# Will this change to a Trainium2 kernel pass its check?

The kernel runs 3 model parts in a row (f5, fnetb, gmlpl) on the 8 cores of one Trainium2 chip. It is written with Tile and Bass and kept as a source tree under src/, which a build step joins into one file. The check builds it, runs it in the instruction-level simulator with the race detector on, and compares the outputs with a reference. The source before the change passes.

## The change

~~~diff
--- a/src/fnetb/ffn.py
+++ b/src/fnetb/ffn.py
@@ -1,51 +1,74 @@
-from src.common import bias
-from src.common.ctx import ACT
+from src.common.ctx import ACT, ALU
 from src.common.pe import accumulate, seed, transpose
+from src.fnetb import norm, rank
 from src.fnetb.config import HALF, KD, KH, OWN, W_DOWN, W_UP
 CUTS = ((0, 8), (8, KH))
-def enter(k):
+def enter(k, n, z):
+    nc, z16, half = k.nc, k["fb.z16"], HALF // 2
+    nc.scalar.copy(out=z16[:, :half], in_=z[:, :half])
+    nc.vector.tensor_copy(out=z16[:, half:], in_=z[:, half:])
     tr = k.arena.bank("fb.x1T")[:, 0, :].rearrange("p (k t) -> p k t", t=128)
     for c in range(3):
-        transpose(k, tr[:, c, :], k["fb.xa"][:, 128 * c : 128 * c + 128])
-    out = k["fb.x1T"][:].rearrange("p (h c) t -> p h c t", h=2)
-    k.nc.vector.tensor_copy(out=out, in_=tr[:, :3, :].rearrange("p c (h t) -> p h c t", h=2))
+        transpose(k, tr[:, c, :], z16[:, 128 * c : 128 * c + 128])
+    nc.vector.bn_stats(out=k["fb.stat"][:, 0:6], in_=z)
+    for t in range(KD):
+        src, out, gain = tr[:, t % 3, OWN * (t // 3) : OWN * (t // 3) + OWN], k["fb.x1T"][:, t, :], rank.gain(k, n, t)
+        if t % 3 == 0:
+            nc.scalar.activation(out=out, in_=src, func=ACT.Copy, scale=gain)
+        else:
+            nc.vector.tensor_scalar_mul(out, src, gain)
     k.exchange.to_partner([(k["fb.y1T"][:], k["fb.x1T"][:])])
-def up(k, n, x, bank, cut):
+def at(bank, m):
+    first = OWN * (m % CUTS[0][1])
+    return bank[:, 0, first : first + OWN]
+def up(k, n, x, bank, tiles):
+    for m in tiles:
+        pairs = [(W_UP[n].view(k, t, 128 * m, 128), x[:, t, :]) for t in range(KD)]
+        accumulate(k, at(bank, m), pairs, start=m % CUTS[0][1] == 0, stop=False)
+def close(k, n, rows, scale, hid, bank, cut):
     for m in range(*cut):
-        out = bank[:, 0, OWN * (m - cut[0]) : OWN * (m - cut[0]) + OWN]
-        pairs = [(W_UP[n].view(k, t, 128 * m, 128), x[:, t, :]) for t in range(KD)]
-        last = accumulate(k, out, [bias.column(k, f"fb.up{n}", OWN, 128 * m)] + pairs)
-    return last
-def bend(k, hid, bank, cut):
-    src = bank[:, 0, : OWN * (cut[1] - cut[0])].rearrange("p (m t) -> p m t", t=OWN)
-    return k.tables.activate(hid[:, slice(*cut), :], src, ACT.Gelu_apprx_tanh)
+        k.nc.tensor.matmul(at(bank, m), lhsT=k[f"fb.rank{n}"][:, 128 * m : 128 * m + 128], rhs=rows, start=False, stop=m == cut[1] - 1)
+    count = cut[1] - cut[0]
+    shape = [128, count, OWN]
+    pre, src = (x.rearrange("p (m t) -> p m t", t=OWN) for x in (k["fb.pre"][:, : OWN * count], bank[:, 0, : OWN * count]))
+    k.nc.vector.tensor_tensor(out=pre, in0=src, in1=scale.unsqueeze(1).broadcast_to(shape), op=ALU.mult)
+    k.tables.activate(hid[:, slice(*cut), :], pre, ACT.Gelu_apprx_tanh)
 def down(k, n, hid, bank, tiles, ours=False):
     for t in tiles:
         for h in range(2):
-            done = k.nc.tensor.matmul(
-                bank[64 * h : 64 * h + 64, 0, :HALF], lhsT=hid[:, t, :], rhs=W_DOWN[n].view(k, t, HALF * h, HALF), start=t == 0 and not ours, stop=t == KH - 1 and not ours
+            k.nc.tensor.matmul(
+                bank[64 * h : 64 * h + 64, 0, :HALF], lhsT=hid[:, t, :], rhs=W_DOWN[n].view(k, t, HALF * h, HALF),
+                start=t == 0 and not ours, stop=t == KH - 1 and not ours,
             )
-    return done
-def theirs(k, n):
-    pipe, banks, total = k.pipe, [k.arena.bank("fb.hid", 2 + i) for i in range(2)], k.arena.bank("fb.theirs")
-    tiles = [k["fb.y1T"], k["fb.hidU"], k["c.idb"], k["c.bias"], *W_UP[n].tiles_of(k), *W_DOWN[n].tiles_of(k), *banks, total]
-    with pipe.section(tiles):
-        ready = []
-        for bank, cut in zip(banks, CUTS):
-            pipe.wait("act", pipe.mark("pe", up(k, n, k["fb.y1T"], bank, cut)))
-            ready.append(pipe.mark("act", bend(k, k["fb.hidU"], bank, cut)))
-        k.tables.swap(ACT.Sqrt)
-        for mark, cut in zip(ready, CUTS):
-            pipe.wait("pe", mark)
-            last = down(k, n, k["fb.hidU"], total, range(*cut))
-        pipe.mark("pe", last)
-    return total
-def run(k, n, residual):
-    for i, cut in enumerate(CUTS):
-        bank = k.arena.bank("fb.hid", i)
-        up(k, n, k["fb.x1T"], bank, cut)
-        bend(k, k["fb.hidT"], bank, cut)
-    total, give, nc = theirs(k, n), k["fb.give"], k.nc
+def run(k, n, z, send, fill):
+    nc, st, small = k.nc, k["fb.stat"], k.arena.bank("fb.small")[:, 0, :]
+    banks, mine, yours = [k.arena.bank("fb.hid", i) for i in range(4)], k["fb.x1T"], k["fb.y1T"]
+    enter(k, n, z)
+    up(k, n, mine, banks[0], range(0, 2))
+    ps = norm.meet(k)
+    up(k, n, mine, banks[0], range(2, 8))
+    sd, rs = norm.deviation(k, ps), st[:, 13:14]
+    k.tables.swap(ACT.Gelu_apprx_tanh)
+    rank.collect(k, ps[:, 0:1], sd, rs)
+    up(k, n, mine, banks[1], range(8, KH))
+    up(k, n, yours, banks[2], range(0, 3))
+    rank.turn(k, small)
+    send()
+    up(k, n, yours, banks[2], range(3, 5))
+    scale = rank.scales(k, small, k["fb.rows"][:], 0)
+    for bank, cut in zip(banks[:2], CUTS):
+        close(k, n, k["fb.rows"][:], scale, k["fb.hidT"], bank, cut)
+    norm.apply(k, z, ps, f"a{n}", rs, (k["fb.res"][:], k["fb.bb"][:, n, :]))
+    up(k, n, yours, banks[2], range(5, 8))
+    up(k, n, yours, banks[3], range(8, KH))
+    scale = rank.scales(k, small, k["fb.rowsP"][:], 1)
+    for bank, cut in zip(banks[2:], CUTS):
+        close(k, n, k["fb.rowsP"][:], scale, k["fb.hidU"], bank, cut)
+    residual = norm.split(k, "fb.res", k["fb.res"])
+    k.tables.swap(ACT.Sqrt)
+    fill()
+    total, give = k.arena.bank("fb.theirs"), k["fb.give"]
+    down(k, n, k["fb.hidU"], total, range(KH))
     for copy, cut in ((nc.scalar.copy, slice(0, 160)), (nc.vector.tensor_copy, slice(160, HALF))):
         copy(out=give[:, cut], in_=total[:, 0, cut])
     k.exchange.to_partner([(k["fb.take"][:], give[:])])
--- a/src/fnetb/norm.py
+++ b/src/fnetb/norm.py
@@ -1,24 +1,33 @@
 from src.common.ctx import ACT, ALU
-from src.common.norm import moments
 from src.common.pe import warm
-def run(k, name, z, out16, out32=None, shift=None):
-    nc, st = k.nc, k["fb.stat"]
-    moments(k, st[:, 6:8], st[:, 0:6].unsqueeze(1), [z])
-    ps = k.arena.bank("fb.moments")[:, 0, :]
+def meet(k):
+    nc, st, ps = k.nc, k["fb.stat"], k.arena.bank("fb.moments")[:, 0, :]
+    nc.vector.bn_aggr(out=st[:, 6:8], in_=st[:, 0:6].unsqueeze(1))
     nc.tensor.matmul(ps[:, 0:2], lhsT=k["c.avg"][:], rhs=st[:, 6:8], start=True, stop=True)
     nc.tensor.matmul(ps[:, 2:3], lhsT=k["c.dif"][:], rhs=st[:, 6:7], start=True, stop=True)
-    warm(k, 1.1, "fb.warm2")
+    return ps
+def deviation(k, ps):
+    nc, st = k.nc, k["fb.stat"]
     nc.scalar.activation(out=st[:, 11:12], in_=ps[:, 2:3], func=ACT.Square)
     nc.vector.tensor_scalar(out=st[:, 10:11], in0=ps[:, 1:2], scalar1=k["c.eps"][:, 0:1], scalar2=None, op0=ALU.add)
     k.tables.activate(st[:, 12:13], st[:, 11:12], ACT.Sqrt, bias=st[:, 10:11])
-    if name[0] == "a":
-        k.tables.swap(ACT.Gelu_apprx_tanh)
-    xg = k["fb.xg"]
-    nc.vector.scalar_tensor_tensor(out=xg[:], in0=z, scalar=ps[:, 0:1], in1=k[f"fb.g_{name}"][:], op0=ALU.subtract, op1=ALU.mult)
-    nc.vector.reciprocal(out=st[:, 12:13], in_=st[:, 12:13])
-    for out, add in ((out16, k[f"fb.b_{name}"][:]), (out32, shift)):
-        if out is not None:
-            nc.vector.scalar_tensor_tensor(out=out, in0=xg[:], scalar=st[:, 12:13], in1=add, op0=ALU.mult, op1=ALU.add)
+    return st[:, 12:13]
+def apply(k, z, ps, name, rs, *outs):
+    vector, xg = k.nc.vector, k["fb.xg"]
+    vector.scalar_tensor_tensor(out=xg[:], in0=z, scalar=ps[:, 0:1], in1=k[f"fb.g_{name}"][:], op0=ALU.subtract, op1=ALU.mult)
+    rs = rs() if callable(rs) else rs
+    for out, shift in outs:
+        vector.scalar_tensor_tensor(out=out, in0=xg[:], scalar=rs, in1=shift, op0=ALU.mult, op1=ALU.add)
+def second(k, n, z, *outs):
+    nc, st, name = k.nc, k["fb.stat"], f"b{n}"
+    nc.vector.bn_stats(out=st[:, 0:6], in_=z)
+    ps = meet(k)
+    warm(k, 1.1, "fb.warm2")
+    sd = deviation(k, ps)
+    def rs():
+        nc.vector.reciprocal(out=sd, in_=sd)
+        return sd
+    apply(k, z, ps, name, rs, *((out, k[f"fb.b_{name}"][:] if shift is None else shift) for out, shift in outs))
 def split(k, name, x, high=None):
     if high is None:
         high = k[f"{name}h"]
--- a/src/fnetb/plan.py
+++ b/src/fnetb/plan.py
@@ -1,5 +1,5 @@
 from src.common.arena import BF16, F32, Banks, Slot
-from src.fnetb.config import HALF, KD, KH, NORMS, OWN, W_COS, W_DOWN, W_SIN, W_UP
+from src.fnetb.config import HALF, HH, KD, KH, NORMS, OWN, W_COS, W_DOWN, W_SIN, W_UP
 SLOTS = [
     *W_COS.slots("f5.attend", "fb.mix1"),
     *W_SIN.slots("f5.attend", "fb.mix1"),
@@ -20,7 +20,20 @@
     Slot("fb.ab", (128, KD, 128), BF16, "fb.mix0", "fb.mix1"),
     Slot("fb.stat", (128, 16), F32, "fb.mix0", "fb.down1"),
     Slot("fb.xg", (128, HALF), F32, "fb.mix0", "fb.down1"),
-    Slot("fb.xa", (128, HALF), BF16, "fb.mix0", "fb.down1"),
+    Slot("fb.z16", (128, HALF), BF16, "fb.mix0", "fb.mix1"),
+    Slot("fb.arows", (4 * KD, 128), BF16, "f5.proj", "f5.hand"),
+    Slot("fb.acols", (128, 4 * KD), F32, "f5.hand", "fb.mix1"),
+    Slot("fb.mixed", (128, 2, KD, 8), BF16, "f5.hand", "fb.mix1"),
+    Slot("fb.pick", (128, 2, 8), BF16, "f5.hand", "fb.mix1"),
+    Slot("fb.mask", (8, 1), F32, "f5.front", "fb.mix1"),
+    Slot("fb.sel", (8, 128), BF16, "f5.front", "fb.up1"),
+    Slot("fb.high", (8, 512), BF16, "f5.hand", "fb.mix1"),
+    *[Slot(f"fb.rank{n}", (8, HH), BF16, first, f"fb.up{n}") for n, first in ((0, "f5.hand"), (1, "fb.mix1"))],
+    Slot("fb.s", (128, 8), BF16, "fb.mix0", "fb.up1"),
+    Slot("fb.rows", (8, OWN), BF16, "fb.mix0", "fb.up1"),
+    Slot("fb.rowsP", (8, OWN), BF16, "f5.hand", "fb.up1"),
+    Slot("fb.scales", (128, 2, OWN), F32, "fb.mix0", "fb.up1"),
+    Slot("fb.pre", (128, 512), F32, "fb.up0", "fb.up1"),
     Slot("fb.res", (128, HALF), F32, "fb.mix0", "fb.down1"),
     Slot("fb.bb", (128, 2, HALF), F32, "f5.proj", "fb.down1"),
     Slot("fb.x1T", (128, KD, OWN), BF16, "fb.mix0", "fb.up1"),
@@ -42,6 +55,9 @@
     "fb.warm2": Banks((7,)),
     "fb.x1T": Banks((6,), 1, BF16),
     "fb.hid": Banks((0, 1, 2, 7)),
+    "fb.acols": Banks((6,)),
+    "fb.rank": Banks((5, 6)),
+    "fb.small": Banks((6,)),
     "fb.ours": Banks((3,)),
     "fb.theirs": Banks((4,)),
 }
--- /dev/null
+++ b/src/fnetb/rank.py
@@ -0,0 +1,60 @@
+from src.common import bias
+from src.common.consts import band
+from src.common.ctx import ALU
+from src.common.pe import accumulate
+from src.common.rows import columns, load_rows
+from src.fnetb.config import HH, KD, OWN, W_UP
+N = 8
+def constants(k):
+    pool, mask, sel = k.nc.gpsimd, k["fb.mask"], k["fb.sel"]
+    pool.memset(mask[:], 0.0)
+    band(k.nc, mask[:], 4, -1.0)
+    pool.memset(sel[:], 1.0)
+    for base, rise in ((-5, 1), (6, -1)):
+        pool.affine_select(out=sel[:], in_=sel[:], compare_op=ALU.is_ge, fill=0.0, base=base, pattern=[[0, 128]], channel_multiplier=rise)
+def load(k):
+    for n in range(2):
+        for i, name in enumerate("gb"):
+            load_rows(k, k["fb.arows"], [(KD * (2 * n + i), k.ins[f"fnetb_{name}_a{n}"][:])], k.nc.sync)
+def gain(k, n, t):
+    at = 2 * KD * n + t
+    return k["fb.acols"][:, at : at + 1]
+def vectors(k):
+    vector, cols, mixed, pick = k.nc.vector, k["fb.acols"], k["fb.mixed"], k["fb.pick"]
+    columns(k, cols, k["fb.arows"], 4 * KD, "fb.acols")
+    vector.memset(mixed[:], 0.0)
+    vector.memset(pick[:], 0.0)
+    for n in range(2):
+        for i, (first, count) in enumerate(((0, 2), (2, 3))):
+            at = KD * (2 * n + i)
+            vector.tensor_copy(out=mixed[:, n, :, first : first + count], in_=cols[:, at : at + KD].unsqueeze(2).broadcast_to([128, KD, count]))
+        row = bias.ROWS[f"fb.up{n}"][0]
+        vector.tensor_copy(out=pick[:, n, 2:5], in_=k["c.idb"][:, row : row + 1].broadcast_to([128, 3]))
+def sums(k, n):
+    at, rank = bias.ROWS[f"fb.up{n}"][1], k[f"fb.rank{n}"]
+    for q in range(HH // 512):
+        ps, cut = k.arena.bank("fb.rank", q)[:N, 0, :], slice(512 * q, 512 * q + 512)
+        pairs = [(k["fb.mixed"][:, n, t, :], W_UP[n].view(k, t, 512 * q, 512)) for t in range(KD)]
+        accumulate(k, ps, [(k["fb.pick"][:, n, :], k["c.bias"][:, at + 512 * q : at + 512 * q + 512])] + pairs)
+        k.nc.scalar.copy(out=k["fb.high"][:], in_=ps)
+        k.nc.vector.scalar_tensor_tensor(out=rank[:, cut], in0=k["fb.high"][:], scalar=k["fb.mask"][:, 0:1], in1=ps, op0=ALU.mult, op1=ALU.add)
+def collect(k, mean, sd, rs):
+    vector, s = k.nc.vector, k["fb.s"]
+    vector.tensor_scalar_mul(s[:, 0:1], mean, -1.0)
+    vector.scalar_tensor_tensor(out=s[:, 1:2], in0=mean, scalar=-1.0, in1=s[:, 0:1], op0=ALU.mult, op1=ALU.subtract)
+    vector.tensor_copy(out=s[:, 2:5:2], in_=sd.broadcast_to([128, 2]))
+    vector.tensor_tensor(out=s[:, 3:4], in0=sd, in1=s[:, 2:3], op=ALU.subtract)
+    vector.reciprocal(out=rs, in_=sd)
+    vector.tensor_copy(out=s[:, 5:6], in_=rs)
+    vector.tensor_tensor(out=s[:, 6:7], in0=rs, in1=s[:, 5:6], op=ALU.subtract)
+    vector.memset(s[:, 7:8], 0.0)
+def turn(k, ps):
+    k.nc.tensor.matmul(ps[:N, 0:OWN], lhsT=k["fb.s"][0:OWN, :], rhs=k["c.idb"][0:OWN, 0:OWN], start=True, stop=True)
+    k.nc.vector.tensor_copy(out=k["fb.rows"][:], in_=ps[:N, 0:OWN])
+    k.exchange.to_partner([(k["fb.rowsP"][:], k["fb.rows"][:])])
+def scales(k, ps, rows, i):
+    at = ps[:, OWN * (1 + i) : OWN * (2 + i)]
+    k.nc.tensor.matmul(at, lhsT=k["fb.sel"][:], rhs=rows, start=True, stop=True)
+    k.nc.scalar.copy(out=k["fb.scales"][:, i, :], in_=at)
+    return k["fb.scales"][:, i, :]
+
--- a/src/gmlpl/inner.py
+++ b/src/gmlpl/inner.py
@@ -13,7 +13,7 @@
                 out=out[:, t, :], in0=w.view(k, t, 0, CH), scalar=column(k, "g_a0", t), in1=extra[:], op0=ALU.mult, op1=ALU.add
             )
         else:
-            vector.tensor_scalar_mul(out[:, t, :], w.view(k, t, 0, CH), column(k, "g_a0", t))
+            k.nc.scalar.activation(out=out[:, t, :], in_=w.view(k, t, 0, CH), func=ACT.Copy, scale=column(k, "g_a0", t))
 def prepare_v(k):
     nc, shift = k.nc, k["g.shift"]
     total, rest = (k.arena.bank("g.rows", i)[:, 0, :CH] for i in range(2))
--- a/src/schedule.py
+++ b/src/schedule.py
@@ -10,6 +10,7 @@
 from src.fnetb import load as fb_load
 from src.fnetb import mix as fb_mix
 from src.fnetb import norm as fb_norm
+from src.fnetb import rank
 from src.fnetb import plan as fb_plan
 from src.gmlpl import inner, outer, position
 from src.gmlpl import load as g_load
@@ -18,7 +19,7 @@
 ORDER += [f"fb.{stage}{n}" for n in range(2) for stage in ("mix", "up", "down")] + ["g.in", "g.out", "end"]
 SLOTS = consts.SLOTS + bias.SLOTS + stream.SLOTS + plan.SLOTS + fb_plan.SLOTS + g_plan.SLOTS
 BANKS = plan.BANKS | fb_plan.BANKS | g_plan.BANKS
-TAIL = ("fb.y1T", "f5.low", "fb.take", "g.x", "g.bns", "fb.out", "g.parts", "g.out")
+TAIL = ("fb.y1T", "fb.rowsP", "f5.low", "fb.take", "g.x", "g.bns", "fb.out", "g.parts", "g.out")
 ENGINES = {getattr(mybir.EngineType, name) for name in ("PE", "Activation", "DVE", "Pool", "SP")}
 def run(k):
     with k.tc.sbuf_pool(name="arena", bufs=1) as sbuf, k.tc.psum_pool(name="banks", bufs=1) as psum:
@@ -36,6 +37,7 @@
     front.run(k)
     load.second(k)
     proj.split(k)
+    rank.constants(k)
     qkv.run(k, BankRing(k.arena, "f5.ring"))
     load.biases(k)
     load.small(k)
@@ -49,6 +51,7 @@
     fb_load.up(k, 0, (2,))
     fb_load.down(k, 0)
     fb_load.vectors(k)
+    rank.load(k)
     g_load.small(k)
     k.exchange.ready(*(k[name][:] for name in ("f5.g2T", "f5.take", "fb.x0")), sends=5)
     proj.keep(k, 0, proj.gate(k, 0))
@@ -60,11 +63,12 @@
     fb_load.up(k, 1, (0, 1))
     fb_hand.enter(k)
     k.stream.pause(arrived=k["fb.x0"][0:1, 0, 0:1])
-    k.exchange.ready(*(k[name][:] for name in ("fb.y1T", "f5.side", "fb.take", "fb.x1")), sends=5)
+    k.exchange.ready(*(k[name][:] for name in ("fb.y1T", "fb.rowsP", "f5.side", "fb.take", "fb.x1")), sends=6)
+    rank.vectors(k)
     fb_mix.prepare(k)
+    rank.sums(k, 0)
     fb_load.spread(k, 0)
     position.vectors(k)
-    warm(k, 1.2, "fb.warm")
 def fnetb(k):
     own = [k["fb.first"]]
     for n in range(2):
@@ -77,29 +81,24 @@
         else:
             fb_load.down(k, 1, (4, 5))
             g_load.half(k, "u")
-        fb_norm.run(k, f"a{n}", z, k["fb.xa"][:], k["fb.res"][:], k["fb.bb"][:, n, :])
-        fb_ffn.enter(k)
-        residual = fb_norm.split(k, "fb.res", k["fb.res"])
-        hand.send_low(k) if n else hand.send_side(k)
         k.stream.pause(arrived=k["fb.y1T"][0:1, 0, 0:1])
         hand.store_next(k) if n else fb_load.down(k, 1, (2, 3))
-        inner.fold(k, "u" if n else "v")
-        z = fb_ffn.run(k, n, residual)
+        z = fb_ffn.run(k, n, z, lambda: (hand.send_low if n else hand.send_side)(k), lambda: inner.fold(k, "u" if n else "v"))
         if n == 0:
-            fb_norm.run(k, "b0", z, k["fb.x2"][:], k["fb.own"][:], k["fb.b_b0"][:])
+            fb_norm.second(k, 0, z, (k["fb.x2"][:], None), (k["fb.own"][:], None))
             fb_hand.again(k)
             own = fb_norm.split(k, "fb.own", k["fb.own"], k["fb.x2"])
             k.stream.pause(arrived=k["fb.x1"][0:1, 0, 0:1])
-            k.exchange.ready(*(k[name][:] for name in TAIL), sends=10)
-            inner.prepare_v(k)
+            k.exchange.ready(*(k[name][:] for name in TAIL), sends=11)
+            rank.sums(k, 1)
             fb_load.spread(k, 1)
-            warm(k, 1.5, "fb.warm")
         else:
-            fb_norm.run(k, "b1", z, k["fb.x2"][:])
+            fb_norm.second(k, 1, z, (k["fb.x2"][:], None))
             fb_hand.leave(k)
             k.stream.pause(arrived=k["g.x"][0:1, 0, 0:1])
             g_load.out(k)
             hand.store(k)
+            inner.prepare_v(k)
             inner.prepare_u(k)
             position.prepare(k)
             position.added(k)
~~~

## Review

The diff adds a send of fb.rows into fb.rowsP in rank.turn and raises two sends counts in src/schedule.py to 6 and 11. Where are to_partner, ready and the stream pause defined and called over src, and which lines hold their counts?

~~~text
$ grep -rnE 'to_partner|exchange\.|sends|pause\(|def ready' src
src/gmlpl/inner.py:61:    k.exchange.gather([(k["g.bns"][:], k["g.bn"][:], "R p j s -> S p j R s")])
src/gmlpl/outer.py:35:            k.exchange.scatter([(k["g.parts"][:, :, j, :], part[:, j, :], "R p (S c) -> S p R c")])
src/gmlpl/outer.py:48:        k.exchange.to_root([out[:, j, :]], [(lambda rank, j=j: out[:, j, 128 * rank : 128 * rank + 128], out[:, j, 0:128])], own=False)
src/gmlpl/outer.py:50:        k.exchange.store([(store[:, j, :], out[:, j, :])])
src/schedule.py:34:    k.exchange.ready(k["f5.modrows"][:])
src/schedule.py:48:    k.stream.pause(k.exchange.last)
src/schedule.py:53:    k.exchange.ready(*(k[name][:] for name in ("f5.g2T", "f5.take", "fb.x0")), sends=5)
src/schedule.py:59:    k.stream.pause(arrived=k["f5.g2T"][0:1, 0, 0:1])
src/schedule.py:62:    k.stream.pause(arrived=k["fb.x0"][0:1, 0, 0:1])
src/schedule.py:63:    k.exchange.ready(*(k[name][:] for name in ("fb.y1T", "f5.side", "fb.take", "fb.x1")), sends=5)
src/schedule.py:84:        k.stream.pause(arrived=k["fb.y1T"][0:1, 0, 0:1])
src/schedule.py:92:            k.stream.pause(arrived=k["fb.x1"][0:1, 0, 0:1])
src/schedule.py:93:            k.exchange.ready(*(k[name][:] for name in TAIL), sends=10)
src/schedule.py:100:            k.stream.pause(arrived=k["g.x"][0:1, 0, 0:1])
src/schedule.py:110:    k.stream.pause(arrived=k["g.bns"][0:1, 0, 0, 0:1].bitcast(BF16))
src/common/stream.py:16:    def pause(self, sent=None, arrived=None):
src/common/exchange.py:17:    def ready(self, *outs, sends=1):
src/common/exchange.py:18:        self.block = self.tc.collective(replica_groups=ALL, shared_outs=list(outs), sems=sends)
src/common/exchange.py:38:    def to_partner(self, parts):
src/fnetb/hand.py:6:        k.exchange.gather([(k["fb.x0"][:, :, cut], y[0:64, cut], BY_TOKEN)], i=16)
src/fnetb/hand.py:12:        k.exchange.gather([(out, k["fb.x2"][64 * h : 64 * h + 64, :], BY_TOKEN)], i=16)
src/fnetb/hand.py:15:    k.exchange.gather([(k["g.x"][:, :, 384 * h : 384 * h + 384], x2[64 * h + 32 : 64 * h + 64, :], BY_TOKEN) for h in range(2)], i=16)
src/fnetb/hand.py:22:    k.exchange.to_root([out[:]], parts)
src/fnetb/hand.py:25:    k.exchange.store([(out[:, 2:4, :], k["g.x"][:]), (out[:, 0:2, :], k["fb.out"][:])])
src/fnetb/ffn.py:12:    k.exchange.to_partner([(k["fb.y1T"][:], k["fb.x1T"][:])])
src/fnetb/ffn.py:51:    k.exchange.to_partner([(k["fb.take"][:], give[:])])
src/f5/hand.py:2:    k.exchange.store([(k.outs[0].rearrange("(j p) c -> p j c", p=128)[:, 2:6, 0:768], k["fb.x0"][:])])
src/f5/hand.py:5:    k.exchange.to_root([side[:]], [(lambda r, j=j: side[16 * r : 16 * r + 16, j, :], y[16 * j : 16 * j + 16, 768:1024]) for j in range(4)])
src/f5/hand.py:8:    k.exchange.to_root([low[:]], [(lambda r, j=j: low[16 * r : 16 * r + 16, j, :], y[64 + 16 * j : 80 + 16 * j, :]) for j in range(2)])
src/f5/hand.py:11:    k.exchange.store([(out[:, 2:6, 768:1024], k["f5.side"][:]), (out[:, 0:2, :], k["f5.low"][:])])
src/f5/front.py:29:    k.stream.pause(k.exchange.last)
src/f5/front.py:30:    k.exchange.ready(k["f5.all"][:])
src/f5/mod.py:21:    k.exchange.gather([(k["f5.modrows"][:], k["f5.modrow"][:], "R p (i c) -> S (R i p) c")], i=6)
src/f5/ffn.py:37:    k.exchange.to_partner([(k["f5.g2T"][:], k["f5.h2T"][:])])
src/f5/ffn.py:49:        k.exchange.to_partner([(take[:, cut], give[:, cut])])
src/f5/attend.py:123:    k.exchange.scatter([(k["f5.all"][:], k["f5.mix"][:], "R p (S t) -> S p R t")])
~~~

The grep showed the places of ready, to_partner and pause but not what sems counts. It lists src/common/exchange.py:17 and 38. What does to_partner take, semaphore and queue, and what does the ready count stand for?

~~~text
$ cat -n src/common/exchange.py | sed -n '1,75p'
1	import concourse.bass as bass
2	from concourse import mybir
3	from concourse.replica_groups import CoreAddress, get_dma_mask_from_physical, logical_to_physical_core_id
4	from src.common.ctx import CORES
5	from src.common.order import until
6	ALL = [list(range(CORES))]
7	ROOT = 0
8	def rank_of(arm):
9	    return arm.logical % CORES
10	def route(arm, rank):
11	    target = logical_to_physical_core_id(arm.logical - rank_of(arm) + rank, arm.node_id_4)
12	    at = CoreAddress.from_physical(target)
13	    return dict(pid=at.pnc, routing_id=at.rid, dma_engine_mask=get_dma_mask_from_physical(arm.pa.phys, target))
14	class Exchange:
15	    def __init__(self, tc):
16	        self.tc, self.block, self.cc, self.sent, self.last = tc, None, None, 0, None
17	    def ready(self, *outs, sends=1):
18	        self.block = self.tc.collective(replica_groups=ALL, shared_outs=list(outs), sems=sends)
19	        self.cc, self.sent = self.block.__enter__(), 0
20	    def _send(self, parts, how, sizes, behind=None):
21	        got, inc = self.cc.sems[self.sent], 0
22	        for out, mine, pattern in parts:
23	            inc += self.cc.remote_dma_broadcast_einops(out, mine, remote_sem=got, sizes=sizes, **{how: pattern})
24	            if behind is not None:
25	                until(self, self.cc.last_trigger.ins, behind)
26	        self.last = self.cc.last_trigger
27	        self.cc.wait_inc(got, inc, acquire=[out for out, _, _ in parts])
28	        self._next()
29	    def _next(self):
30	        self.sent += 1
31	        if self.sent == len(self.cc.sems):
32	            self.block.__exit__(None, None, None)
33	    def gather(self, parts, behind=None, **sizes):
34	        self._send(parts, "repeat", sizes, behind)
35	    def arms(self, *engines):
36	        for arm in self.tc.SwitchCoreId([getattr(mybir.EngineType, e) for e in engines], n=128):
37	            yield arm, rank_of(arm)
38	    def to_partner(self, parts):
39	        got = self.cc.sems[self.sent]
40	        for arm, rank in self.arms("Pool"):
41	            how = route(arm, rank ^ 1)
42	            assert how["dma_engine_mask"] == 0xFFFF
43	            to = dict(rid=how["routing_id"], pnc=how["pid"], write_sem=got.sem)
44	            pieces = [([bass.Src(mine)], [bass.Dst(out, **to)]) for out, mine in parts]
45	            self.cc.remote_dma_fused([bass.RemoteDMATransfer(dma_engine_mask=0xFFFF, pieces=pieces)])
46	        self.cc.wait_inc(got, 16, acquire=[out for out, _ in parts])
47	        self._next()
48	    def to_root(self, outs, parts, own=True):
49	        got = self.cc.sems[self.sent]
50	        for arm, rank in self.arms("Pool"):
51	            how = route(arm, ROOT)
52	            if own or rank != ROOT:
53	                to = dict(rid=how["routing_id"], pnc=how["pid"], write_sem=got.sem)
54	                pieces = [([bass.Src(mine)], [bass.Dst(view(rank), **to)]) for view, mine in parts]
55	                self.cc.remote_dma_fused([bass.RemoteDMATransfer(dma_engine_mask=how["dma_engine_mask"], pieces=pieces)])
56	            if rank == ROOT:
57	                base, node = arm.logical - rank, arm.node_id_4
58	                cores = [logical_to_physical_core_id(base + r, node) for r in range(CORES) if own or r != ROOT]
59	                self.cc.wait_inc(got, sum(get_dma_mask_from_physical(c, arm.pa.phys).bit_count() for c in cores), acquire=list(outs))
60	        self._next()
61	    def store(self, parts):
62	        for _, rank in self.arms("SP"):
63	            for out, in_ in parts if rank == ROOT else ():
64	                self.tc.nc.sync.dma_start(out=out, in_=in_)
65	    def scatter(self, parts, **sizes):
66	        self._send(parts, "rearrange", sizes)
~~~

The same grep shows pause defined at src/common/stream.py:16 and called with k["fb.y1T"] at src/schedule.py:84, which the diff now runs ahead of the send in fb_ffn.run. What does pause block, and on what queue?

~~~text
$ cat -n src/common/stream.py | sed -n '1,70p'
1	from src.common.arena import BF16, Slot
2	from src.common.order import until
3	RING = 10
4	SLOTS = [Slot("c.tick", (1, 16), BF16, "start", "end")]
5	class Stream:
6	    def __init__(self, k):
7	        self.k, self.turn = k, 0
8	        self.sems = [k.tc.alloc_semaphore(f"load{i}") for i in range(RING)]
9	    def load(self, slot, parts, queue=None):
10	        queue = queue or self.k.nc.sync
11	        sem = self.sems[self.turn % RING]
12	        self.turn += 1
13	        with self.k.tc.tile_critical(done={(sem, 16 * len(parts)): [self.k[slot]]}):
14	            for out, in_ in parts:
15	                queue.dma_start(out=out, in_=in_).then_inc(sem, 16)
16	    def pause(self, sent=None, arrived=None):
17	        source = self.k["c.zero"][0:1, 0:1] if arrived is None else arrived
18	        tick = self.k.nc.sync.dma_start(out=self.k["c.tick"][:, 0 : source.free_size()], in_=source)
19	        if sent is not None:
20	            until(self.k, tick.ins, sent)
~~~

The diff edits src/schedule.py, and the grep shows the pauses there. In what order did exchanges, pauses, loads and ffn stages stand before the change, and how do the sends of each ready add up?

~~~text
$ cat -n src/schedule.py | sed -n '14,93p'
14	from src.gmlpl import inner, outer, position
15	from src.gmlpl import load as g_load
16	from src.gmlpl import plan as g_plan
17	ORDER = ["start", "f5.front", "f5.qkv", "f5.attend", "f5.proj", "f5.up", "f5.down", "f5.hand"]
18	ORDER += [f"fb.{stage}{n}" for n in range(2) for stage in ("mix", "up", "down")] + ["g.in", "g.out", "end"]
19	SLOTS = consts.SLOTS + bias.SLOTS + stream.SLOTS + plan.SLOTS + fb_plan.SLOTS + g_plan.SLOTS
20	BANKS = plan.BANKS | fb_plan.BANKS | g_plan.BANKS
21	TAIL = ("fb.y1T", "f5.low", "fb.take", "g.x", "g.bns", "fb.out", "g.parts", "g.out")
22	ENGINES = {getattr(mybir.EngineType, name) for name in ("PE", "Activation", "DVE", "Pool", "SP")}
23	def run(k):
24	    with k.tc.sbuf_pool(name="arena", bufs=1) as sbuf, k.tc.psum_pool(name="banks", bufs=1) as psum:
25	        k.arena = Arena(sbuf, psum, SLOTS, BANKS, ORDER)
26	        k.exchange, k.stream, k.tables, k.pipe = Exchange(k.tc), stream.Stream(k), Tables(k), pipeline.Pipeline(k)
27	        with k.tc.manual_schedule(engines=ENGINES):
28	            f5(k)
29	            fnetb(k)
30	            gmlpl(k)
31	def f5(k):
32	    consts.identity(k)
33	    load.first(k)
34	    k.exchange.ready(k["f5.modrows"][:])
35	    bias.clear(k)
36	    front.run(k)
37	    load.second(k)
38	    proj.split(k)
39	    qkv.run(k, BankRing(k.arena, "f5.ring"))
40	    load.biases(k)
41	    load.small(k)
42	    fb_load.biases(k)
43	    g_load.biases(k)
44	    fb_load.rows(k)
45	    fb_load.fourier(k)
46	    fb_load.up(k, 0, (0, 1))
47	    attend.run(k)
48	    k.stream.pause(k.exchange.last)
49	    fb_load.up(k, 0, (2,))
50	    fb_load.down(k, 0)
51	    fb_load.vectors(k)
52	    g_load.small(k)
53	    k.exchange.ready(*(k[name][:] for name in ("f5.g2T", "f5.take", "fb.x0")), sends=5)
54	    proj.keep(k, 0, proj.gate(k, 0))
55	    warm(k, 1.0, "f5.warm")
56	    proj.run(k)
57	    ffn.run(k)
58	    position.mask(k)
59	    k.stream.pause(arrived=k["f5.g2T"][0:1, 0, 0:1])
60	    fb_load.up(k, 1, (0, 1))
61	    fb_hand.enter(k)
62	    k.stream.pause(arrived=k["fb.x0"][0:1, 0, 0:1])
63	    k.exchange.ready(*(k[name][:] for name in ("fb.y1T", "f5.side", "fb.take", "fb.x1")), sends=5)
64	    fb_mix.prepare(k)
65	    fb_load.spread(k, 0)
66	    position.vectors(k)
67	    warm(k, 1.2, "fb.warm")
68	def fnetb(k):
69	    own = [k["fb.first"]]
70	    for n in range(2):
71	        z = fb_mix.begin(k, own)
72	        fb_mix.run(k, n, z)
73	        if n == 0:
74	            fb_load.up(k, 1, (2,))
75	            fb_load.down(k, 1, (0, 1))
76	            g_load.half(k, "v")
77	        else:
78	            fb_load.down(k, 1, (4, 5))
79	            g_load.half(k, "u")
80	        fb_norm.run(k, f"a{n}", z, k["fb.xa"][:], k["fb.res"][:], k["fb.bb"][:, n, :])
81	        fb_ffn.enter(k)
82	        residual = fb_norm.split(k, "fb.res", k["fb.res"])
83	        hand.send_low(k) if n else hand.send_side(k)
84	        k.stream.pause(arrived=k["fb.y1T"][0:1, 0, 0:1])
85	        hand.store_next(k) if n else fb_load.down(k, 1, (2, 3))
86	        inner.fold(k, "u" if n else "v")
87	        z = fb_ffn.run(k, n, residual)
88	        if n == 0:
89	            fb_norm.run(k, "b0", z, k["fb.x2"][:], k["fb.own"][:], k["fb.b_b0"][:])
90	            fb_hand.again(k)
91	            own = fb_norm.split(k, "fb.own", k["fb.own"], k["fb.x2"])
92	            k.stream.pause(arrived=k["fb.x1"][0:1, 0, 0:1])
93	            k.exchange.ready(*(k[name][:] for name in TAIL), sends=10)
~~~

src/schedule.py:81-84 sends y1T in fb_ffn.enter before the pause reads fb.y1T; the diff moves enter into fb_ffn.run, behind that pause. Hazards named: an unwritten or remotely overwritten fb.y1T read, a queue cycle, a shared place for fb.rowsP, PSUM bank reuse. From shared_outs at src/common/exchange.py:18, where does Tile treat shared tiles and unwritten reads?

~~~text
$ grep -rnE 'shared_outs|def wait_inc|acquire|[Uu]ninitiali[sz]ed|before (it|being) (is )?writ|never written|unwritten' lib/concourse
(library or docs, not printed)
~~~

The grep did not show what collective does; lib/concourse/timeline_sim.py:176 shows a flag that checks uninitialized reads. Since the pause now precedes the y1T send, what do the pages in docs say of shared_outs and of a read inside the collective before wait_inc acquires?

~~~text
$ grep -rnE 'shared_outs|acquire=|collective\(|[Uu]ninit' docs
(library or docs, not printed)
~~~

The grep showed no statement about a read ahead of wait_inc; it pointed to docs/trainium-docs/programming-models/02-tile.md:87 on shared_outs. What does that page say of tile users and of reading a tile that nothing has written?

~~~text
$ cat -n docs/trainium-docs/programming-models/02-tile.md | sed -n '62,125p'
(library or docs, not printed)
~~~

Under pool reuse, line 87 of the page wants a tile that other cores write to be named by the signal permitting those writes, in release= (for remote_sem_update also in synchronizes=), or in a collective's shared_outs; the lines read state nothing on reads before wait_inc. Another hazard in the diff: run takes bank fb.small (6) before enter takes fb.x1T (6). From src/schedule.py:25 and the plan import, how does Arena place slots and banks, and when does a tile end?

~~~text
$ cat -n src/common/arena.py | sed -n '1,75p'
1	import random
2	from dataclasses import dataclass
3	from concourse import mybir
4	F32, BF16 = mybir.dt.float32, mybir.dt.bfloat16
5	SBUF_BYTES = 206 * 1024
6	BANK_BYTES = 2048
7	WIDTH = {F32: 4, BF16: 2}
8	@dataclass(frozen=True)
9	class Slot:
10	    name: str
11	    shape: tuple
12	    dtype: object
13	    first: str
14	    last: str
15	    @property
16	    def nbytes(self):
17	        size = WIDTH[self.dtype]
18	        for n in self.shape[1:]:
19	            size *= n
20	        return -(-size // 32) * 32
21	def pack(slots, index):
22	    at, done = {}, []
23	    for s in slots:
24	        lo, hi = index[s.first], index[s.last]
25	        spot = 0
26	        for a, b in sorted((a, b) for a, b, i, j in done if i <= hi and lo <= j):
27	            if spot + s.nbytes <= a:
28	                break
29	            spot = max(spot, b)
30	        if spot + s.nbytes > SBUF_BYTES:
31	            return None
32	        at[s.name] = spot
33	        done.append((spot, spot + s.nbytes, lo, hi))
34	    return at
35	def place(slots, order):
36	    index = {stage: i for i, stage in enumerate(order)}
37	    for i, stage in enumerate(order):
38	        live = sum(s.nbytes for s in slots if index[s.first] <= i <= index[s.last])
39	        assert live <= SBUF_BYTES, f"{stage} needs {live} bytes of {SBUF_BYTES}"
40	    for seed in range(400):
41	        noise = random.Random(seed)
42	        span = {s.name: (index[s.last] - index[s.first] + 1) * (1 + (noise.random() if seed else 0)) for s in slots}
43	        at = pack(sorted(slots, key=lambda s: (-span[s.name], -s.nbytes)), index)
44	        if at:
45	            return at
46	    raise AssertionError("no packing found: shorten the life of some slots")
47	@dataclass(frozen=True)
48	class Banks:
49	    firsts: tuple
50	    count: int = 1
51	    dtype: object = F32
52	class Arena:
53	    def __init__(self, sbuf, psum, slots, banks, order):
54	        self.sbuf, self.psum, self.banks = sbuf, psum, banks
55	        self.slots = {s.name: s for s in slots}
56	        assert len(self.slots) == len(slots), "two slots have the same name"
57	        self.at = place(slots, order)
58	        self.live = {}
59	    def __getitem__(self, name):
60	        if name not in self.live:
61	            s, flat = self.slots[name], name.replace(".", "_")
62	            self.live[name] = self.sbuf.tile(list(s.shape), s.dtype, name=flat, tag=flat, offset=self.at[name])
63	        return self.live[name]
64	    def bank(self, use, i=0):
65	        b = self.banks[use]
66	        first = b.firsts[i % len(b.firsts)]
67	        name = f"bank{first}_{b.count}_{'f' if b.dtype == F32 else 'h'}"
68	        shape = [128, b.count, BANK_BYTES // WIDTH[b.dtype]]
69	        return self.psum.tile(shape, b.dtype, name=name, tag=name, offset=first * BANK_BYTES)
70	class BankRing:
71	    def __init__(self, arena, use):
72	        self.arena, self.use, self.turn = arena, use, 0
73	    def next(self):
74	        self.turn += 1
75	        return self.arena.bank(self.use, self.turn - 1)
~~~

src/common/arena.py:64-69 shows bank makes a new tile at each call, and lines 59-63 keep one tile per slot. Open: fb.small made before fb.x1T on bank 6, and the early fb.y1T read. Which slots and stages hold fb.y1T and the f5 tiles, and which banks has each use?

~~~text
$ grep -rnE 'Banks\(\(|fb\.y1T|fb\.hid[UT]"|bank\("fb\.|Slot\("f5\.(g2T|h2T|take|give|side|low|wd)' src
src/gmlpl/plan.py:40:    "g.wpT": Banks((6,), 1, BF16),
src/gmlpl/plan.py:41:    "g.cols": Banks((7,)),
src/gmlpl/plan.py:42:    "g.add": Banks((3, 7)),
src/gmlpl/plan.py:43:    "g.xT": Banks((0, 1, 2), 1, BF16),
src/gmlpl/plan.py:44:    "g.warm": Banks((5,)),
src/gmlpl/plan.py:45:    "g.warm2": Banks((4,)),
src/gmlpl/plan.py:46:    "g.rows": Banks((5, 6)),
src/gmlpl/plan.py:47:    "g.v": Banks((3, 4)),
src/gmlpl/plan.py:48:    "g.u": Banks((5, 6, 7)),
src/gmlpl/plan.py:49:    "g.side": Banks((0, 1, 2)),
src/gmlpl/plan.py:50:    "g.part": Banks((3, 4, 5, 6)),
src/gmlpl/plan.py:51:    "g.sum": Banks((7, 2)),
src/schedule.py:21:TAIL = ("fb.y1T", "f5.low", "fb.take", "g.x", "g.bns", "fb.out", "g.parts", "g.out")
src/schedule.py:63:    k.exchange.ready(*(k[name][:] for name in ("fb.y1T", "f5.side", "fb.take", "fb.x1")), sends=5)
src/schedule.py:84:        k.stream.pause(arrived=k["fb.y1T"][0:1, 0, 0:1])
src/fnetb/mix.py:4:    ps = k.arena.bank("fb.cst")[:, 0, :].rearrange("p (j c) -> p j c", c=128)
src/fnetb/mix.py:10:    ps = k.arena.bank("fb.tokens", c)[:, 0, :128]
src/fnetb/mix.py:24:    ps = k.arena.bank("fb.channels")[:, 0, :HALF]
src/fnetb/norm.py:7:    ps = k.arena.bank("fb.moments")[:, 0, :]
src/fnetb/plan.py:27:    Slot("fb.y1T", (128, KD, OWN), BF16, "f5.hand", "fb.up1"),
src/fnetb/plan.py:28:    Slot("fb.hidT", (128, KH, OWN), BF16, "fb.up0", "fb.down1"),
src/fnetb/plan.py:29:    Slot("fb.hidU", (128, KH, OWN), BF16, "fb.up0", "fb.down1"),
src/fnetb/plan.py:36:    "fb.cst": Banks((4,), 1, BF16),
src/fnetb/plan.py:37:    "fb.spread": Banks((2, 3, 7)),
src/fnetb/plan.py:38:    "fb.warm": Banks((1,)),
src/fnetb/plan.py:39:    "fb.tokens": Banks((0, 1, 2, 3)),
src/fnetb/plan.py:40:    "fb.channels": Banks((4,)),
src/fnetb/plan.py:41:    "fb.moments": Banks((5,)),
src/fnetb/plan.py:42:    "fb.warm2": Banks((7,)),
src/fnetb/plan.py:43:    "fb.x1T": Banks((6,), 1, BF16),
src/fnetb/plan.py:44:    "fb.hid": Banks((0, 1, 2, 7)),
src/fnetb/plan.py:45:    "fb.ours": Banks((3,)),
src/fnetb/plan.py:46:    "fb.theirs": Banks((4,)),
src/fnetb/ffn.py:7:    tr = k.arena.bank("fb.x1T")[:, 0, :].rearrange("p (k t) -> p k t", t=128)
src/fnetb/ffn.py:12:    k.exchange.to_partner([(k["fb.y1T"][:], k["fb.x1T"][:])])
src/fnetb/ffn.py:30:    pipe, banks, total = k.pipe, [k.arena.bank("fb.hid", 2 + i) for i in range(2)], k.arena.bank("fb.theirs")
src/fnetb/ffn.py:31:    tiles = [k["fb.y1T"], k["fb.hidU"], k["c.idb"], k["c.bias"], *W_UP[n].tiles_of(k), *W_DOWN[n].tiles_of(k), *banks, total]
src/fnetb/ffn.py:35:            pipe.wait("act", pipe.mark("pe", up(k, n, k["fb.y1T"], bank, cut)))
src/fnetb/ffn.py:36:            ready.append(pipe.mark("act", bend(k, k["fb.hidU"], bank, cut)))
src/fnetb/ffn.py:40:            last = down(k, n, k["fb.hidU"], total, range(*cut))
(68 lines in all)
~~~

src/fnetb/plan.py:27 gives fb.y1T a slot from f5.hand to fb.up1 with no writer printed but the to_partner of src/fnetb/ffn.py:12. With the pause ahead of that send the read has no send before it in round 0. Which lib lines report such a read, as race or as unwritten or stale memory?

~~~text
$ grep -rnE '(not been|never been|not yet|was never|without being|is not) (written|initiali)|uninitialized (read|mem|data)|[Uu]ninitialized_read|stale (read|tile)|read of (a )?released|RaceError|[Rr]ace detected|data race' lib/concourse
(library or docs, not printed)
~~~

The grep pointed to check_uninitialized_reads, a flag default True at lib/concourse/bass_interp_rust.pyi:453, without its scope. What do the docs say of a read that no write precedes?

~~~text
$ grep -rnE 'race detector|[Rr]ead.*(before|never|nothing|no one).*(writ|wrote|land|arriv)|(reads|read) (of )?(uninit|unwritten|garbage|stale)|wait_inc|other cores'"'"' writes' docs/trainium-docs
(library or docs, not printed)
~~~

The docs hits did not name the check for a read no write precedes. Another hazard from src/schedule.py:83-85: send_side and send_low now follow the pause, so their source slots may end sooner. Which f5 slots reach into fb stages, and which slots begin at fb.up0 or fb.up1, W_DOWN parts included?

~~~text
$ grep -rnE 'Slot\("f5\..*"fb\.[a-z0-9]+"\)|"fb\.up[01]", *"|W_DOWN.*(=|slots)|slots\(.*"fb\.(mix|up)|def (send|store|half|down|parts|slots)|y = k|y, |"f5\.(side|low)"' src
src/gmlpl/inner.py:66:    flip(k, k["g.xn"], k["g.hT"], [nc.scalar.copy, nc.vector.tensor_copy, nc.scalar.copy])
src/gmlpl/plan.py:4:    *W_U.slots("fb.mix1", "g.in"),
src/gmlpl/plan.py:5:    *W_V.slots("fb.mix0", "fb.mix1"),
src/gmlpl/plan.py:20:    Slot("g.wvf", (128, KX, CH), BF16, "fb.up0", "g.in"),
src/gmlpl/plan.py:22:    Slot("g.extra", (128, CH), F32, "fb.up0", "fb.down1"),
src/gmlpl/load.py:19:def half(k, name):
src/schedule.py:21:TAIL = ("fb.y1T", "f5.low", "fb.take", "g.x", "g.bns", "fb.out", "g.parts", "g.out")
src/schedule.py:63:    k.exchange.ready(*(k[name][:] for name in ("fb.y1T", "f5.side", "fb.take", "fb.x1")), sends=5)
src/common/norm.py:18:    return k.nc.scalar.activation(out=out, in_=x, func=ACT.Identity, scale=rs, bias=off)
src/common/weights.py:11:    def slots(self, first, last, later=None, late=()):
src/common/exchange.py:61:    def store(self, parts):
src/fnetb/config.py:9:W_DOWN = [Matrix(f"fb.wdown{n}.", KH, D) for n in range(2)]
src/fnetb/hand.py:3:    y = k["f5.y"]
src/fnetb/hand.py:16:def send(k):
src/fnetb/hand.py:23:def store(k):
src/fnetb/plan.py:4:    *W_COS.slots("f5.attend", "fb.mix1"),
src/fnetb/plan.py:5:    *W_SIN.slots("f5.attend", "fb.mix1"),
src/fnetb/plan.py:10:    *W_UP[0].slots("f5.attend", "fb.up0", "f5.proj", (2,)),
src/fnetb/plan.py:11:    *W_DOWN[0].slots("f5.proj", "fb.down0"),
src/fnetb/plan.py:12:    *W_UP[1].slots("f5.up", "fb.up1", "fb.mix0", (2,)),
src/fnetb/plan.py:13:    *W_DOWN[1].slots("fb.mix0", "fb.down1", "fb.mix1", (4, 5)),
src/fnetb/plan.py:28:    Slot("fb.hidT", (128, KH, OWN), BF16, "fb.up0", "fb.down1"),
src/fnetb/plan.py:29:    Slot("fb.hidU", (128, KH, OWN), BF16, "fb.up0", "fb.down1"),
src/fnetb/ffn.py:22:def down(k, n, hid, bank, tiles, ours=False):
src/fnetb/ffn.py:26:                bank[64 * h : 64 * h + 64, 0, :HALF], lhsT=hid[:, t, :], rhs=W_DOWN[n].view(k, t, HALF * h, HALF), start=t == 0 and not ours, stop=t == KH - 1 and not ours
src/fnetb/ffn.py:38:        for mark, cut in zip(ready, CUTS):
src/fnetb/ffn.py:49:    for copy, cut in ((nc.scalar.copy, slice(0, 160)), (nc.vector.tensor_copy, slice(160, HALF))):
src/fnetb/load.py:9:def down(k, n, which=None):
src/build.py:120:            body = n.body if isinstance(n.body, list) else [n.body]
src/build.py:138:                        self.visit(y, inner, top)
src/build.py:185:            if x not in begun and (x in m.strong or not any(needs(x, y, set()) for y in begun - set(order))):
src/f5/config.py:12:W_DOWN = Matrix("f5.wdown", KH, D)
src/f5/hand.py:1:def store_next(k):
src/f5/hand.py:3:def send_side(k):
src/f5/hand.py:4:    y, side = k["f5.y"], k["f5.side"]
src/f5/hand.py:6:def send_low(k):
src/f5/hand.py:7:    y, low = k["f5.y"], k["f5.low"]
src/f5/hand.py:9:def store(k):
src/f5/hand.py:11:    k.exchange.store([(out[:, 2:6, 768:1024], k["f5.side"][:]), (out[:, 0:2, :], k["f5.low"][:])])
src/f5/plan.py:17:    *W_DOWN.slots("f5.front", "f5.down"),
(48 lines in all)
~~~

The last result shows f5.y as source of send_side and send_low, and W_V from fb.mix0 to fb.mix1; it shows no end for f5.y. The pause on fb.y1T ahead of its send remains the heaviest hazard. Does the simulator report that read?

## Verdict

1. The change moves enter, with the send into fb.y1T, into ffn.run, adds the fb.rowsP send and moves prepare_v into round 1, after hand.store.
2. Before: src/schedule.py:81 traced the send and its wait_inc (src/common/exchange.py:46, acquire fb.y1T) ahead of the pause at line 84, so the SP read at src/common/stream.py:18 followed the arrival.
3. Now the pause stays ahead of fb_ffn.run. In round 0 only the ready at line 63 precedes it, which lists fb.y1T but puts no data there. The printed lines show no write to the tile before this read. Its slot opens at f5.hand (src/fnetb/plan.py:27), so its bytes are unwritten or likely an earlier tensor's.
4. The flag check_uninitialized_reads defaults to True at lib/concourse/bass_interp_rust.pyi:453; its scope was not read, but it likely covers such a read. The SP queue likely reaches the pause before the partner's data.
5. Counts: 5 to 6 and 10 to 11 each add one send, fb.rowsP; closed.
6. Open: fb.small is made before fb.x1T on bank 6; W_V ends at fb.mix1 while prepare_v runs later, its reads not read; f5.y's end was not shown; the packing was not computed. A cycle of waits from these is possible but weighs less.
7. The early read of fb.y1T weighs most and comes out as a bad read.

Forecast: bad read.

## The check

~~~text
tile_stack_f5_fnetb_gmlpl.py: 41 modules, 1666 lines
E   concourse.bass_interp.WorkerFailure: Worker process crashed during simulation: 2 (exit code 1), 3 (exit code 1), 4 (exit code 1), 5 (exit code 1), 6 (exit code 1), 7 (exit code 1), 8 (exit code 1)
E   Worker 2 raised RuntimeError: Attempt to read data for sbuf tensor fb_y1T_1829 (id: 115) accessed memory that's potentially conflicting with
E     - f5_give_1493 (debug: Some(OpDebugInfo(OpDebugInfoData { op_name: None, tensorizer_id: None, filename: Some("tile_stack_f5_fnetb_gmlpl.py"), lineno: Some(92), bass_funcname: Some("common_arena__Arena.__getitem__"), kernel_name: Some("test_tile_stack_f5_fnetb_gmlpl:timed_kernel"), 
E    [len(self.mem_ids) = 201]
E   caused by RuntimeError: in instruction I-2019: OpDebugInfo(OpDebugInfoData { op_name: None, tensorizer_id: None, filename: Some("tile_stack_f5_fnetb_gmlpl.py"), lineno: Some(321), bass_funcname: Some("common_stream__Stream.pause"), kernel_name: Some("test_tile_stack_f5_fnetb_gmlpl:timed_kernel"), 
E   (The other workers' errors are in this exception's `raised`, and on stderr.)
1 failed
~~~

## Finding the cause

The run reports at Stream.pause a read of fb_y1T whose bytes f5_give wrote, so the early read was the cause in round 0. What do the changed lines around the pause in src/schedule.py read now, and what stands between the pause and fb_ffn.run?

~~~text
$ cat -n src/schedule.py | sed -n '60,118p'
60	    ffn.run(k)
61	    position.mask(k)
62	    k.stream.pause(arrived=k["f5.g2T"][0:1, 0, 0:1])
63	    fb_load.up(k, 1, (0, 1))
64	    fb_hand.enter(k)
65	    k.stream.pause(arrived=k["fb.x0"][0:1, 0, 0:1])
66	    k.exchange.ready(*(k[name][:] for name in ("fb.y1T", "fb.rowsP", "f5.side", "fb.take", "fb.x1")), sends=6)
67	    rank.vectors(k)
68	    fb_mix.prepare(k)
69	    rank.sums(k, 0)
70	    fb_load.spread(k, 0)
71	    position.vectors(k)
72	def fnetb(k):
73	    own = [k["fb.first"]]
74	    for n in range(2):
75	        z = fb_mix.begin(k, own)
76	        fb_mix.run(k, n, z)
77	        if n == 0:
78	            fb_load.up(k, 1, (2,))
79	            fb_load.down(k, 1, (0, 1))
80	            g_load.half(k, "v")
81	        else:
82	            fb_load.down(k, 1, (4, 5))
83	            g_load.half(k, "u")
84	        k.stream.pause(arrived=k["fb.y1T"][0:1, 0, 0:1])
85	        hand.store_next(k) if n else fb_load.down(k, 1, (2, 3))
86	        z = fb_ffn.run(k, n, z, lambda: (hand.send_low if n else hand.send_side)(k), lambda: inner.fold(k, "u" if n else "v"))
87	        if n == 0:
88	            fb_norm.second(k, 0, z, (k["fb.x2"][:], None), (k["fb.own"][:], None))
89	            fb_hand.again(k)
90	            own = fb_norm.split(k, "fb.own", k["fb.own"], k["fb.x2"])
91	            k.stream.pause(arrived=k["fb.x1"][0:1, 0, 0:1])
92	            k.exchange.ready(*(k[name][:] for name in TAIL), sends=11)
93	            rank.sums(k, 1)
94	            fb_load.spread(k, 1)
95	        else:
96	            fb_norm.second(k, 1, z, (k["fb.x2"][:], None))
97	            fb_hand.leave(k)
98	            k.stream.pause(arrived=k["g.x"][0:1, 0, 0:1])
99	            g_load.out(k)
100	            hand.store(k)
101	            inner.prepare_v(k)
102	            inner.prepare_u(k)
103	            position.prepare(k)
104	            position.added(k)
105	            warm(k, 1.2, "g.warm")
106	def gmlpl(k):
107	    inner.gate_half(k)
108	    fb_hand.send(k)
109	    k.stream.pause(arrived=k["g.bns"][0:1, 0, 0, 0:1].bitcast(BF16))
110	    fb_hand.store(k)
111	    inner.other_norm(k)
112	    outer.stats(k)
113	    inner.other_half(k)
114	    warm(k, 0.6, "g.warm2")
115	    outer.gate(k)
116	    outer.project(k)
117	    outer.residual(k)
118	    outer.finish(k)
~~~

The run names f5_give as the tensor that last wrote the bytes under fb_y1T, and send_side now follows the pause and the loads. Which stages do f5.give, f5.y, f5.side and f5.low span in src/f5/plan.py?

~~~text
$ cat -n src/f5/plan.py | sed -n '30,75p'
30	    Slot("f5.spread", (128, TILES, 2, 128), BF16, "f5.front", "f5.front"),
31	    Slot("f5.cosT", (128, 2, T), BF16, "f5.front", "f5.qkv"),
32	    Slot("f5.wf", (128, 3, KD, 128), BF16, "f5.qkv", "f5.attend"),
33	    Slot("f5.bqkv", (128, 3), F32, "f5.qkv", "f5.attend"),
34	    Slot("f5.bv", (128, 2), BF16, "f5.qkv", "f5.attend"),
35	    Slot("f5.raw", (128, 2, T), BF16, "f5.qkv", "f5.qkv"),
36	    Slot("f5.rot", (128, 4, 2, HALF), BF16, "f5.qkv", "f5.qkv"),
37	    Slot("f5.q0", (128, T), BF16, "start", "f5.attend"),
38	    Slot("f5.q1", (128, T), BF16, "start", "f5.attend"),
39	    Slot("f5.k0", (128, T), BF16, "start", "f5.attend"),
40	    Slot("f5.k1", (128, T), BF16, "start", "f5.attend"),
41	    Slot("f5.v", (128, TILES, 3, 64), BF16, "start", "f5.attend"),
42	    Slot("f5.max", (128, 4, 3, 2), F32, "f5.attend", "f5.attend"),
43	    Slot("f5.maxb", (128, 4, 3), BF16, "f5.attend", "f5.attend"),
44	    Slot("f5.p0", (128, TILES, HALF), BF16, "f5.attend", "f5.attend"),
45	    Slot("f5.p1", (128, TILES, HALF), BF16, "f5.attend", "f5.attend"),
46	    Slot("f5.sum", (128, T), F32, "f5.attend", "f5.attend"),
47	    Slot("f5.mix", (128, T), BF16, "f5.attend", "f5.proj"),
48	    Slot("f5.all", (128, 8, OWN), BF16, "f5.front", "f5.proj"),
49	    Slot("f5.t", (OWN, 1024), F32, "f5.proj", "f5.down"),
50	    Slot("f5.xa", (OWN, 1024), F32, "f5.proj", "f5.down"),
51	    Slot("f5.stat2", (OWN, 24), F32, "f5.proj", "f5.up"),
52	    Slot("f5.xn2", (OWN, 1024), BF16, "f5.proj", "f5.up"),
53	    Slot("f5.h2T", (128, KD, OWN), BF16, "f5.up", "f5.up"),
54	    Slot("f5.g2T", (128, KD, OWN), BF16, "f5.attend", "f5.up"),
55	    Slot("f5.hidT", (128, KH, OWN), BF16, "f5.up", "f5.down"),
56	    Slot("f5.hidU", (128, KH, OWN), BF16, "f5.up", "f5.down"),
57	    Slot("f5.give", (OWN, 1024), BF16, "f5.down", "f5.down"),
58	    Slot("f5.take", (OWN, 1024), BF16, "f5.attend", "f5.down"),
59	    Slot("f5.y", (OWN, 1024), BF16, "f5.down", "g.in"),
60	    Slot("f5.side", (128, 4, 256), BF16, "f5.attend", "g.out"),
61	    Slot("f5.low", (128, 2, 1024), BF16, "f5.attend", "g.out"),
62	]
63	BANKS = {
64	    "f5.mod": Banks((0,), 2),
65	    "f5.cols": Banks((2,)),
66	    "f5.flip": Banks((3, 4, 5), 1, BF16),
67	    "f5.warm": Banks((1,)),
68	    "f5.ring": Banks(tuple(range(1, 5))),
69	    "f5.angle": Banks((6, 7)),
70	    "f5.fold": Banks((7,)),
71	    "f5.warm2": Banks((0,)),
72	    "f5.small": Banks((0, 1)),
73	    "f5.acc": Banks((2, 3)),
74	    "f5.wide": Banks((4, 6), 2),
75	    "f5.gate": Banks((0, 1, 3, 7)),
~~~

The diff moves prepare_v from round 0 to the stage after leave, while src/gmlpl/plan.py:5 ends W_V at fb.mix1. Which tiles do fold and prepare_v read and write in src/gmlpl/inner.py?

~~~text
$ cat -n src/gmlpl/inner.py | sed -n '1,45p'
1	from src.common import bias
2	from src.common.ctx import ACT, ALU
3	from src.common.norm import center, moments
4	from src.common.pe import accumulate, transpose, warm
5	from src.gmlpl.config import CH, KC, KD, KX, W_U, W_V, column
6	MEAN, VAR, RS, NEG = 24, 25, 26, 27
7	def fold(k, name):
8	    vector, extra, w, out = k.nc.vector, k["g.extra"], {"v": W_V, "u": W_U}[name], k[f"g.w{name}f"]
9	    for t in range(KX):
10	        if t + KX < KD:
11	            vector.tensor_scalar_mul(extra[:], w.view(k, t + KX, 0, CH), column(k, "g_a0", t + KX))
12	            vector.scalar_tensor_tensor(
13	                out=out[:, t, :], in0=w.view(k, t, 0, CH), scalar=column(k, "g_a0", t), in1=extra[:], op0=ALU.mult, op1=ALU.add
14	            )
15	        else:
16	            k.nc.scalar.activation(out=out[:, t, :], in_=w.view(k, t, 0, CH), func=ACT.Copy, scale=column(k, "g_a0", t))
17	def prepare_v(k):
18	    nc, shift = k.nc, k["g.shift"]
19	    total, rest = (k.arena.bank("g.rows", i)[:, 0, :CH] for i in range(2))
20	    accumulate(k, rest, [(shift[:, t : t + 1].broadcast_to([128, 128]), W_V.view(k, t, 0, CH)) for t in range(KD)] + [bias.pair(k, "g.v", 128, 0, CH)])
21	    nc.scalar.copy(out=k["g.rest"][:], in_=rest)
22	    accumulate(k, total, [(k["g.ones"][:], k["g.wvf"][:, t, :]) for t in range(KX)])
23	    nc.scalar.copy(out=k["g.total"][:], in_=total)
24	def prepare_u(k):
25	    ps = k.arena.bank("g.cols")[:, 0, :KC]
26	    for m in range(KC):
27	        accumulate(k, ps[:, m : m + 1], [(W_U.view(k, t, 128 * m, 128), k["g.shift"][:, t : t + 1]) for t in range(KD)])
28	    k.nc.vector.tensor_tensor(out=k["g.bu"][:], in0=ps, in1=k["g.cols"][:, 22 : 22 + KC], op=ALU.add)
29	def flip(k, x, out, evacuate):
30	    for b in range(KX // 2):
31	        ps = k.arena.bank("g.xT", b)[:, 0, :].rearrange("p (c t) -> p c t", t=256)
32	        for c in range(2):
33	            for j in range(2):
34	                transpose(k, ps[:, c, 128 * j : 128 * j + 128], x[:, j, 256 * b + 128 * c : 256 * b + 128 * c + 128])
35	        evacuate[b](out=out[:, 2 * b : 2 * b + 2, :], in_=ps[:, :2, :])
36	def stats(k):
37	    st, x = k["g.stat"], k["g.x"]
38	    for j in range(2):
39	        raw = st[:, j, 0:18].rearrange("p (c s) -> p c s", s=6)
40	        moments(k, st[:, j, MEAN : VAR + 1], raw, [x[:, j, 0:512], x[:, j, 512:768], x[:, j, 0:256]])
41	    k.tables.activate(st[:, :, RS : RS + 1], st[:, :, VAR : VAR + 1], ACT.Sqrt, bias=k["c.eps"][:, 1:2])
42	    k.tables.swap(ACT.Gelu_apprx_tanh)
43	    k.nc.vector.reciprocal(out=st[:, :, RS : RS + 1], in_=st[:, :, RS : RS + 1])
44	    k.nc.vector.tensor_scalar_mul(st[:, :, NEG : NEG + 1], st[:, :, RS : RS + 1], -1.0)
45	def gate_half(k):
~~~

src/f5/plan.py:57 ends f5.give at f5.down, f5.y lasts to g.in, and prepare_v reads W_V at src/gmlpl/inner.py:20. Worker 2's message concerns a read of fb.y1T. Does tracing enter ahead of the pause, as before the change, cure the read?

The message names a read of fb_y1T, issued by Stream.pause, whose bytes were last written through f5_give. src/f5/plan.py:57 ends f5.give at f5.down, and src/fnetb/plan.py:27 opens fb.y1T at f5.hand, so the two may share bytes. The pause at src/schedule.py:84 copies one element of fb.y1T into c.tick on SP. Before the change fb_ffn.enter was traced ahead of it, and to_partner's wait_inc with acquire fb.y1T made the copy wait for the partner's data. The change moved enter into fb_ffn.run, called at line 86, so in round 0 the pause has no arrival to wait for and reads the leftovers of f5.give. In round 1 the pause likewise precedes that round's send.

~~~diff
--- a/src/fnetb/ffn.py
+++ b/src/fnetb/ffn.py
@@ -43,7 +43,6 @@
 def run(k, n, z, send, fill):
     nc, st, small = k.nc, k["fb.stat"], k.arena.bank("fb.small")[:, 0, :]
     banks, mine, yours = [k.arena.bank("fb.hid", i) for i in range(4)], k["fb.x1T"], k["fb.y1T"]
-    enter(k, n, z)
     up(k, n, mine, banks[0], range(0, 2))
     ps = norm.meet(k)
     up(k, n, mine, banks[0], range(2, 8))
--- a/src/schedule.py
+++ b/src/schedule.py
@@ -81,6 +81,7 @@
         else:
             fb_load.down(k, 1, (4, 5))
             g_load.half(k, "u")
+        fb_ffn.enter(k, n, z)
         k.stream.pause(arrived=k["fb.y1T"][0:1, 0, 0:1])
         hand.store_next(k) if n else fb_load.down(k, 1, (2, 3))
         z = fb_ffn.run(k, n, z, lambda: (hand.send_low if n else hand.send_side)(k), lambda: inner.fold(k, "u" if n else "v"))
~~~

The read of fb.y1T at the pause should wait for the arrival in both rounds, and the reported conflict should go away. The kernel likely passes; the remaining doubt is prepare_v reading W_V after its slot's last stage, fb.mix1.

~~~text
tile_stack_f5_fnetb_gmlpl.py: 41 modules, 1666 lines
Relative error of output 0 in the simulator: 2.510e-03
Relative error of output 1 in the simulator: 4.193e-03
Relative error of output 2 in the simulator: 5.779e-03
1 passed
~~~

The fix was run again with one part left out at a time (lines of the changed kernel):
- src/fnetb/ffn.py:46: needed; without it: E   IndexError: list index out of range
- src/schedule.py:84: needed; without it: E   AssertionError: kernel rebound tc/nc attribute(s): [('tc', '_current_collective')]

## Why

In the changed src/schedule.py, the pause at line 84 copies one element of fb.y1T into c.tick on nc.sync. The change moved fb_ffn.enter, whose to_partner sends into the partner's fb.y1T and names fb.y1T in wait_inc's acquire, into fb_ffn.run at line 86. In round 0 the pause was therefore traced with no earlier send into fb.y1T. Worker 2's message fits: in Stream.pause, a read of fb_y1T potentially conflicts with f5_give, whose slot ends at f5.down, before fb.y1T begins. With enter traced ahead of the pause again, the kernel passed. The patch changed both rounds and also takes fb.x1T before fb.small on bank 6; no run separates these.

To carry away: the pause on fb.y1T failed when round 0's send was traced after it, and held with each round's send traced first, as before the change.

Read before the verdict: src/common/exchange.py:1-75, src/common/stream.py:1-70, src/schedule.py:14-93, docs/trainium-docs/programming-models/02-tile.md:62-125, src/common/arena.py:1-75.
